# Will this change to a Trainium2 kernel pass its check?

The kernel runs 3 model parts in a row (vith, minicpm2, bitnet) on the 8 cores of one Trainium2 chip. It is written with Tile and Bass and kept as a source tree under src/, which a build step joins into one file. The check builds it, runs it in the instruction-level simulator with the race detector on, and compares the outputs with a reference. The source before the change passes.

## The change

~~~diff
--- a/src/bitnet/cache.py
+++ b/src/bitnet/cache.py
@@ -5,8 +5,7 @@
 def load_keys(k, stream):
     tile = k.buf("b_kn")
     src = k.ins["bitnet_k_past"].rearrange("b h s e -> (b h s) e").rearrange("(g p i) e -> p g i e", p=P, i=RUN)
-    half = PAIRS // RUN // 2
-    stream.fill(tile, [(tile[:, s, :, :], src[:, s, :, :]) for s in (slice(0, half), slice(half, PAIRS // RUN))])
+    stream.fill(tile, [(tile[:], src)])
 def load_values(k, stream):
     tile = k.buf("b_vn")
     src = k.ins["bitnet_v_past"].rearrange("b h (c i) e -> i c (b h) e", i=RUN)
--- a/src/bitnet/plan.py
+++ b/src/bitnet/plan.py
@@ -7,12 +7,12 @@
 SHARDS |= {f"bitnet_{n}": (ALL, None, None, None) for n in ("k_past", "v_past")}
 VECTORS = [("bitnet_g_a", c.TILES, P)]
 LOADS = [
-    Load("b_wqkv", "bitnet_w_q", pieces=2, cols=(0, Q_OWN)),
+    Load("b_wqkv", "bitnet_w_q", cols=(0, Q_OWN)),
     Load("b_wqkv", "bitnet_w_k", cols=(Q_OWN, Q_OWN + KV_OWN)),
     Load("b_wqkv", "bitnet_w_v", cols=(Q_OWN + KV_OWN, Q_OWN + 2 * KV_OWN)),
-    Load("b_wo", "bitnet_w_o", pieces=2),
-    Load("b_wg", "bitnet_w_gate", "(p k) n -> p k n", pieces=2),
-    Load("b_wu", "bitnet_w_up", "(p k) n -> p k n", pieces=2),
+    Load("b_wo", "bitnet_w_o"),
+    Load("b_wg", "bitnet_w_gate", "(p k) n -> p k n"),
+    Load("b_wu", "bitnet_w_up", "(p k) n -> p k n"),
 ]
 def plan(a):
     a.buf("b_kn", (P, PAIRS // 4, 4, c.HD), BF16, "v_attn", "v_ffnA")
--- a/src/common/stream.py
+++ b/src/common/stream.py
@@ -1,25 +1,29 @@
 from dataclasses import dataclass
-from src.common.dims import P
+from src.common.dims import P, size
 from src.common.order import wait_for
-RING = 6
+RING = 2
+PIECE = 256 * 1024
+DEPTH = 3
 @dataclass
 class Load:
     buf: str
     src: str
     layout: str = "(k p) n -> p k n"
     p: int = P
-    pieces: int = 1
     cols: tuple = ()
 class Stream:
     def __init__(self, k):
         self.k, self.n = k, 0
         self.sems = [k.tc.alloc_semaphore(f"stream{i}") for i in range(RING)]
     def fill(self, tile, copies, after=None):
-        sem = self.sems[self.n % RING]
+        sem, sync = self.sems[self.n % RING], self.k.nc.sync
         self.n += 1
-        with self.k.tc.tile_critical(name=f"load{self.n}", done={(sem, 16 * len(copies)): [tile[:]]}) as section:
-            for dst, src in copies:
-                self.k.nc.sync.dma_start(out=dst, in_=src).then_inc(sem, 16)
+        pieces = [p for dst, src in copies for p in split(dst, src)]
+        with self.k.tc.tile_critical(name=f"load{self.n}", done={(sem, 16 * len(pieces)): [tile[:]]}) as section:
+            for i, (dst, src) in enumerate(pieces):
+                if i >= DEPTH:
+                    sync.wait_ge(sem, 16 * (i - DEPTH + 1))
+                sync.dma_start(out=dst, in_=src).then_inc(sem, 16)
         if after is not None:
             wait_for(self.k, section, after, "this load must not compete with the exchange before")
     def issue(self, loads, gate=False):
@@ -28,12 +32,16 @@
             tile, copies = self.k.buf(buf), []
             for load in (x for x in loads if x.buf == buf):
                 src = self.k.ins[load.src].rearrange(load.layout, p=load.p)
-                n = src.shape[1]
                 a, b = load.cols or (0, src.shape[2])
-                for i in range(load.pieces):
-                    lo, hi = n * i // load.pieces, n * (i + 1) // load.pieces
-                    copies.append((tile[: load.p, lo:hi, a:b], src[:, lo:hi, :]))
+                copies.append((tile[: load.p, :, a:b], src))
             self.fill(tile, copies, after)
+def split(dst, src):
+    total = size(dst.dtype)
+    for d in dst.shape:
+        total *= d
+    k, n = dst.shape[1], -(-total // PIECE)
+    step = max(1, k // n)
+    return [(dst[:, i : min(i + step, k)], src[:, i : min(i + step, k)]) for i in range(0, k, step)]
 def burst(k, name, tile, copies, engine):
     sem = k.tc.alloc_semaphore(name)
     with k.tc.tile_critical(name=name, done={(sem, 16 * len(copies)): [tile[:]]}):
--- a/src/minicpm2/plan.py
+++ b/src/minicpm2/plan.py
@@ -11,10 +11,10 @@
     Load("m_wqkv", "minicpm2_w_q", cols=(0, Q)),
     Load("m_wqkv", "minicpm2_w_k", cols=(Q, Q + K)),
     Load("m_wqkv", "minicpm2_w_v", cols=(Q + K, Q + 2 * K)),
-    Load("m_wo", "minicpm2_w_o", "(p k) n -> p k n", pieces=6),
-    Load("m_wg", "minicpm2_w_gate", pieces=2),
-    Load("m_wu", "minicpm2_w_up", pieces=2),
-    Load("m_wdown", "minicpm2_w_down", p=c.FF_P, pieces=2),
+    Load("m_wo", "minicpm2_w_o", "(p k) n -> p k n"),
+    Load("m_wg", "minicpm2_w_gate"),
+    Load("m_wu", "minicpm2_w_up"),
+    Load("m_wdown", "minicpm2_w_down", p=c.FF_P),
 ]
 PHASES = {"A": ("v_ffnB", "m_qkvA", "m_qkvB", "m_ffnA", "m_ffnB"), "B": ("m_qkvA", "m_qkvB", "m_ffnA", "m_ffnB", "b_qkv")}
 def plan(a):
--- a/src/vith/plan.py
+++ b/src/vith/plan.py
@@ -21,9 +21,9 @@
     Load("v_wv", "vith_w_v", "(p k) n -> p k n"),
 ]
 LOADS = [
-    Load("v_wo", "vith_w_o", "(p k) n -> p k n", pieces=5),
-    Load("v_wup", "vith_w_up", pieces=2),
-    Load("v_wdown", "vith_w_down", pieces=2),
+    Load("v_wo", "vith_w_o", "(p k) n -> p k n"),
+    Load("v_wup", "vith_w_up"),
+    Load("v_wdown", "vith_w_down"),
 ]
 def plan(a):
     a.buf("v_x", (P, CHUNKS, c.D), BF16, "start", "v_qkv")
~~~

## Review

The change cuts RING from 6 to 2 semaphores, splits loads into pieces with 256 KiB as the target size, and makes the sync queue wait within a load on partial counts. The first question is how src/common/stream.py stands before the change: who waits on each ring semaphore, and whether any clear or rebase of its count is written there.

~~~text
$ cat -n src/common/stream.py | sed -n '1,60p'
1	from dataclasses import dataclass
2	from src.common.dims import P
3	from src.common.order import wait_for
4	RING = 6
5	@dataclass
6	class Load:
7	    buf: str
8	    src: str
9	    layout: str = "(k p) n -> p k n"
10	    p: int = P
11	    pieces: int = 1
12	    cols: tuple = ()
13	class Stream:
14	    def __init__(self, k):
15	        self.k, self.n = k, 0
16	        self.sems = [k.tc.alloc_semaphore(f"stream{i}") for i in range(RING)]
17	    def fill(self, tile, copies, after=None):
18	        sem = self.sems[self.n % RING]
19	        self.n += 1
20	        with self.k.tc.tile_critical(name=f"load{self.n}", done={(sem, 16 * len(copies)): [tile[:]]}) as section:
21	            for dst, src in copies:
22	                self.k.nc.sync.dma_start(out=dst, in_=src).then_inc(sem, 16)
23	        if after is not None:
24	            wait_for(self.k, section, after, "this load must not compete with the exchange before")
25	    def issue(self, loads, gate=False):
26	        after = self.k.latest if gate else None
27	        for buf in dict.fromkeys(load.buf for load in loads):
28	            tile, copies = self.k.buf(buf), []
29	            for load in (x for x in loads if x.buf == buf):
30	                src = self.k.ins[load.src].rearrange(load.layout, p=load.p)
31	                n = src.shape[1]
32	                a, b = load.cols or (0, src.shape[2])
33	                for i in range(load.pieces):
34	                    lo, hi = n * i // load.pieces, n * (i + 1) // load.pieces
35	                    copies.append((tile[: load.p, lo:hi, a:b], src[:, lo:hi, :]))
36	            self.fill(tile, copies, after)
37	def burst(k, name, tile, copies, engine):
38	    sem = k.tc.alloc_semaphore(name)
39	    with k.tc.tile_critical(name=name, done={(sem, 16 * len(copies)): [tile[:]]}):
40	        for dst, src in copies:
41	            engine.dma_start(out=dst, in_=src).then_inc(sem, 16)
~~~

Both fill and burst raise a section's semaphore by 16 per copy and name its final count in done; the lines show no clear or rebase. Hazards opened: ring reuse after two loads, partial waits with several copies in flight, a blocked sync queue, pieces that miss part of a tile. Where does lib/concourse handle tile_critical and its done counts?

~~~text
$ grep -rnE 'tile_critical|done_sems|\bdone\b ?[:=]|def wait_ge|semaphore race|sem.*race' lib/concourse
(library or docs, not printed)
~~~

The search pointed to the definition of tile_critical with done at line 849 of lib/concourse/tile_rust.pyi. The rules for that argument decide the ring hazard. What do these lines say about counts, reuse of a semaphore by a later section, waits inside a section, and clears of the semaphore?

~~~text
$ cat -n lib/concourse/tile_rust.pyi | sed -n '845,912p'
(library or docs, not printed)
~~~

The partial waits in fill depend on how a DMA raises its semaphore. Where does docs/ speak of DMA completion order, of increments by 16, and of a wait on a partial count?

~~~text
$ grep -rnE 'partial|by 16|16 (times|queues|engines|DMA)|different increments|semaphore race|in order|done=' docs
(library or docs, not printed)
~~~

The stub showed the signature of tile_critical without rules. The docs search pointed to lines 118 to 160 of docs/trainium-docs/programming-models/02-tile.md for done sections, and to line 150 of 05-dma-engines.md for how one DMA raises a semaphore in parts. What do the section rules say about shared semaphores, and about a wait inside the body?

~~~text
$ cat -n docs/trainium-docs/programming-models/02-tile.md | sed -n '114,166p'
(library or docs, not printed)
~~~

Lines 147 and 157 showed that a listed semaphore may be shared: counts run from the entry, the entry count is added to a body wait_ge, and an increment waits for the count of the section before. That orders ring reuse. What must the kernel itself do in a done section, in particular about partial waits while several copies run?

~~~text
$ cat -n docs/trainium-docs/programming-models/02-tile.md | sed -n '166,200p'
(library or docs, not printed)
~~~

Lines 157 and 169 showed that ring reuse is counted by Tile, while order within a body is left to the kernel. The lines did not settle a partial wait with three copies in flight. Where does lib/concourse decide whether a wait met by increments of several DMAs on one semaphore is refused as a race?

~~~text
$ grep -rnE '(ambiguous|different|other|which|several|in.flight|unordered|racy|race|concurrent).{0,60}(increment|semaphore)|(increment|semaphore).{0,60}(ambiguous|unordered|racy|race|concurrent)' lib/concourse/bass_interp.py
(library or docs, not printed)
~~~

Line 2868 of the interpreter named a race-detector replay ahead of the semaphore increment; the lines found did not show a rule for partial waits. Which other file under lib holds the detector's rule for a wait whose value increments of different, unordered DMAs can reach?

~~~text
$ grep -rnE '[Ss]emaphore race|SemaphoreRace|class .*Race|race.{0,40}wait_ge|wait.{0,60}(different|unordered|racing|concurrent|any of).{0,30}(increment|inc)|[Ii]ncrement.{0,60}(not ordered|unordered|different order|any order)' lib/concourse
(library or docs, not printed)
~~~

The search pointed to SemaphoreRace at line 42 and RaceDetector at line 112 of lib/concourse/race_detector.pyi. The hazard is the wait before the fourth piece, with three earlier pieces outstanding on one semaphore. What do these lines state about the condition for SemaphoreRace, and about increments and waits?

~~~text
$ cat -n lib/concourse/race_detector.pyi | sed -n '36,115p'
(library or docs, not printed)
~~~

The stub of race_detector.pyi gives no condition for SemaphoreRace, so that question stays open. The changed fill also needs size from src.common.dims, and the piece counts follow from tile shapes. Where does src define size, the weight tiles and the dimensions, and where are fill, issue and wait_for used?

~~~text
$ grep -rnE 'def size|\.fill\(|stream\.issue|Stream\(|def wait_for|a\.buf\("(b_kn|b_vn|b_wqkv|b_wo|b_wg|b_wu|m_w[a-z]+|v_w[a-z]+)|buf\("(v|m|b)_w|^(P|PAIRS|D|HD|FF|Q|K|FF_P|FF_OWN|Q_OWN|KV_OWN|TILES|CHUNKS|RUN)\b.*=|manual_schedule' src
src/main.py:29:        stack.enter_context(tc.manual_schedule())
src/minicpm2/config.py:4:Q, K = C.COLS, C.HD
src/minicpm2/plan.py:25:    a.buf("m_wqkv", (P, c.TILES, Q + 2 * K), BF16, "v_attn", "m_qkvB")
src/minicpm2/plan.py:26:    a.buf("m_wo", (P, c.TILES, c.D), BF16, "v_attn", "m_ffnA")
src/minicpm2/plan.py:27:    a.buf("m_wg", (P, c.TILES, c.FF_TILES * c.FF_P), BF16, "v_ffnA", "m_ffnB")
src/minicpm2/plan.py:28:    a.buf("m_wu", (P, c.TILES, c.FF_TILES * c.FF_P), BF16, "v_ffnA", "m_ffnB")
src/minicpm2/plan.py:29:    a.buf("m_wdown", (c.FF_P, c.FF_TILES, c.D), BF16, "v_ffnA", "m_ffnB")
src/minicpm2/ffn.py:23:    yield from down.partial(k, c, k.buf(f"m_hid{g.name}"), k.buf("m_wdown"), part)
src/minicpm2/out_proj.py:7:    yield from residual.project(k, c, mix, k.buf("m_wo"), k.buf(f"m_mixT{g.name}"), k.buf(f"m_x{g.name}")[:], k.buf(f"m_x1{g.name}")[:])
src/minicpm2/qkv.py:9:    nc, w, hg, kk = k.nc, k.buf("m_wqkv"), box(k, f"{g.name}0", CORES, c.TILES, g.mine), k.buf("m_kk")
src/minicpm2/qkv.py:22:    nc, w, hg = k.nc, k.buf("m_wqkv"), box(k, f"{g.name}0", CORES, c.TILES, g.mine)
src/schedule.py:39:    stream = Stream(k)
src/schedule.py:50:    stream.issue(v_plan.QKV_LOADS)
src/schedule.py:63:    stream.issue(v_plan.LOADS)
src/schedule.py:73:    stream.issue(m_plan.LOADS[:4])
src/schedule.py:82:    loads = [(2 + i, call(stream.issue, [load], True), 0) for i, load in enumerate(m_plan.LOADS[4:])]
src/schedule.py:87:    run(weave(qkv, (1, call(stream.issue, b_plan.LOADS[:3], True), 0)))
src/schedule.py:94:    ffn = [(2, m_out_proj.project(k, B), 0), *spread(second, 3), (9, call(stream.issue, b_plan.LOADS[3:4], True), 0)]
src/schedule.py:95:    ffn += [(10, call(v_handover.store, k), 0), (11, call(stream.issue, b_plan.LOADS[4:5], True), 0)]
src/schedule.py:103:    stream.issue(b_plan.LOADS[5:], True)
src/common/dims.py:2:P = 128
src/common/dims.py:10:CHUNKS = 4
src/common/dims.py:13:def size(dtype):
src/common/stream.py:36:            self.fill(tile, copies, after)
src/common/order.py:2:def wait_for(k, later, earlier, reason):
src/vith/plan.py:38:    a.buf("v_wo", (P, c.TILES, c.D), BF16, "start", "v_out")
src/vith/plan.py:39:    a.buf("v_wup", (P, c.TILES, c.FF_TILES * P), BF16, "start", "v_ffnB")
src/vith/plan.py:40:    a.buf("v_wdown", (P, c.FF_TILES, c.D), BF16, "start", "v_ffnB")
src/vith/ffn.py:12:        k.latest = accumulate(nc, acc, [(k.buf("v_wup")[:, i, cols], by_owner(h, i)) for i in range(c.TILES)])
src/vith/ffn.py:18:    yield from down.partial(k, c, k.buf(f"v_hid{g.name}"), k.buf("v_wdown"), part)
src/vith/out_proj.py:7:    yield from residual.project(k, c, mix, k.buf("v_wo"), k.buf(f"v_mixT{g.name}"), k.buf(f"v_x{g.name}")[:], k.buf(f"v_x1{g.name}")[:])
src/vith/qkv.py:21:        pairs = [(hT[:, i, rows], k.buf("v_wv")[:, i, :]) for i in range(c.TILES)]
src/bitnet/config.py:9:PAIRS = SEQ * KV
src/bitnet/config.py:10:Q_OWN, KV_OWN = C.D // CORES, KV * C.HD // CORES
src/bitnet/config.py:11:FF_OWN = 3456 // CORES
src/bitnet/plan.py:18:    a.buf("b_kn", (P, PAIRS // 4, 4, c.HD), BF16, "v_attn", "v_ffnA")
src/bitnet/plan.py:20:    a.buf("b_vn", (PAST, PAIRS, c.HD), BF16, "m_qkvB", "b_attn")
src/bitnet/plan.py:21:    a.buf("b_wqkv", (P, c.TILES, Q_OWN + 2 * KV_OWN), BF16, "m_qkvA", "b_qkv")
src/bitnet/plan.py:22:    a.buf("b_wo", (P, c.TILES, Q_OWN), BF16, "m_ffnA", "b_out")
src/bitnet/plan.py:23:    a.buf("b_wg", (P, c.TILES, FF_OWN), BF16, "m_ffnA2", "b_ffn")
(50 lines in all)
~~~

The grep placed manual_schedule at src/main.py line 29, size at line 13 of src/common/dims.py, and the listed stream.issue calls in src/schedule.py. The count rule for outstanding pieces is still open. Where do the docs treat several DMAs in flight on one semaphore and a wait below their total?

~~~text
$ grep -rnE '(same|one|single|share[sd]?|per) (a |one )?(DMA )?semaphore|SemaphoreRace|race detector.{0,80}(semaphore|DMA)|which (DMA|transfer)|below (the|their) total|intermediate (value|count)' docs/trainium-docs
(library or docs, not printed)
~~~

Line 152 of docs/trainium-docs/engines/05-dma-engines.md showed that with two DMAs in flight on one semaphore a wait for a count of one can pass early by the other's part. What do the lines around it add on the order of DMAs of one queue and on what the simulator refuses?

~~~text
$ cat -n docs/trainium-docs/engines/05-dma-engines.md | sed -n '128,165p'
(library or docs, not printed)
~~~

Lines 149 to 152 of 05-dma-engines.md showed that one DMA raises its semaphore in parts, and that a wait for one DMA's count can pass on another's increments. They did not show what the simulator refuses. Ring reuse is ordered by the section rule; exact piece counts, the body of size and the detector's rule remain unread. Does the check stop at the partial wait?

## Verdict

1. The change makes split cut loads into pieces, puts a wait_ge before the fourth and later pieces, and cuts RING from 6 to 2. Before, src/common/stream.py lines 20 to 22 issued copies with no wait_ge written in the body, and done listed the total.
2. Ring reuse: 02-tile.md lines 147 and 157 count from the section's entry, and an increment waits for the previous section's count. This closes reuse of a semaphore by a later load.
3. Blocked queue: each new wait counts pieces issued earlier on nc.sync in the same body, so it does not wait for a later instruction. Deadlock is unlikely; the gates in src/schedule.py were not followed.
4. Coverage and memory: split ranges over the whole second dimension, and done still lists the full count and whole tile. No buffer line changes. The body of size in src/common/dims.py was not read.
5. The weightiest risk is the wait for 16 with pieces 0, 1 and 2 in flight on one semaphore. By 05-dma-engines.md lines 149 to 152, parts of pieces 1 and 2 can meet it before piece 0 has landed. Later waits are alike. m_wo was cut in six before and likely exceeds three pieces now.
6. The data would survive, since readers wait for the total, but the detector likely refuses the wait. Its rule was not seen, so this is weighed as open.

Forecast: semaphore race.

## The check

~~~text
tile_stack_vith_minicpm2_bitnet.py: 48 modules, 1491 lines
E   concourse.bass_interp.WorkerRaceCondition: Worker process crashed during simulation: 1 (exit code 1), 2 (exit code 1), 3 (exit code 1), 4 (exit code 1), 5 (exit code 1), 6 (exit code 1), 7 (exit code 1), 8 (exit code 1)
E   Worker 1 raised bass_rust.SemaphoreRace: SP (I-299) waits for semaphore $102 stream1 >= 48, which can be met by SP (I-295) (incremented it to 48) and also by SP (I-297) (incremented it to 80): on hardware the wait may pass after either.
E   (The other workers' errors are in this exception's `raised`, and on stderr.)
1 failed
~~~

## Finding the cause

The check answered that it stops at a SemaphoreRace: I-299 on SP waits for stream1 >= 48, which I-295 and I-297 can meet with counts of 48 and 80. What does check.log add on I-299, I-295, I-297 and the load they belong to?

~~~text
$ grep -rnE 'I-29[0-9]|stream[01]|load[0-9]+|SemaphoreRace|stream\.py' check.log
29:bass_rust.SemaphoreRace: SP (I-299) waits for semaphore $102 stream1 >= 48, which can be met by SP (I-295) (incremented it to 48) and also by SP (I-297) (incremented it to 80): on hardware the wait may pass after either.
43:bass_rust.SemaphoreRace: SP (I-299) waits for semaphore $102 stream1 >= 48, which can be met by SP (I-295) (incremented it to 48) and also by SP (I-297) (incremented it to 80): on hardware the wait may pass after either.
57:bass_rust.SemaphoreRace: SP (I-299) waits for semaphore $102 stream1 >= 48, which can be met by SP (I-295) (incremented it to 48) and also by SP (I-297) (incremented it to 80): on hardware the wait may pass after either.
71:bass_rust.SemaphoreRace: SP (I-299) waits for semaphore $102 stream1 >= 48, which can be met by SP (I-295) (incremented it to 48) and also by SP (I-297) (incremented it to 80): on hardware the wait may pass after either.
85:bass_rust.SemaphoreRace: SP (I-299) waits for semaphore $102 stream1 >= 48, which can be met by SP (I-295) (incremented it to 48) and also by SP (I-297) (incremented it to 80): on hardware the wait may pass after either.
99:bass_rust.SemaphoreRace: SP (I-299) waits for semaphore $102 stream1 >= 48, which can be met by SP (I-295) (incremented it to 48) and also by SP (I-297) (incremented it to 80): on hardware the wait may pass after either.
113:bass_rust.SemaphoreRace: SP (I-299) waits for semaphore $102 stream1 >= 48, which can be met by SP (I-295) (incremented it to 48) and also by SP (I-297) (incremented it to 80): on hardware the wait may pass after either.
127:bass_rust.SemaphoreRace: SP (I-299) waits for semaphore $102 stream1 >= 48, which can be met by SP (I-295) (incremented it to 48) and also by SP (I-297) (incremented it to 80): on hardware the wait may pass after either.
142:E   Worker 1 raised bass_rust.SemaphoreRace: SP (I-299) waits for semaphore $102 stream1 >= 48, which can be met by SP (I-295) (incremented it to 48) and also by SP (I-297) (incremented it to 80): on hardware the wait may pass after either.
~~~

check.log repeats that message and in these lines names neither a load nor a source line. A base of 32 on stream1 would make 48 the first partial count of a later load. Which loads does src/vith/plan.py list first, and with what shapes, so that piece counts can be derived?

~~~text
$ cat -n src/vith/plan.py | sed -n '1,45p'
1	from src.common.dims import BF16, CHUNKS, CORES, F32, P
2	from src.common.groups import GROUPS
3	from src.common.stream import Load
4	from src.vith.config import C as c
5	ALL = ("core_a", "core_b", "hbm")
6	SHARDS = {f"vith_{n}": (None, ALL) for n in ("w_q", "w_k", "w_v", "w_up")}
7	SHARDS |= {f"vith_{n}": (ALL,) for n in ("b_q", "b_k", "b_v", "b_up")}
8	SHARDS["vith_w_down"] = (ALL, None)
9	VECTORS = [
10	    ("vith_b_q", c.HEADS, c.HD),
11	    ("vith_b_k", c.HEADS, c.HD),
12	    ("vith_b_o", c.TILES, P),
13	    ("vith_g_m", c.TILES, P),
14	    ("vith_b_m", c.TILES, P),
15	    ("vith_b_up", c.FF_TILES, P),
16	    ("vith_b_down", c.TILES, P),
17	]
18	QKV_LOADS = [
19	    Load("v_wk", "vith_w_k", "(p k) n -> p k n"),
20	    Load("v_wq", "vith_w_q", "(p k) n -> p k n"),
21	    Load("v_wv", "vith_w_v", "(p k) n -> p k n"),
22	]
23	LOADS = [
24	    Load("v_wo", "vith_w_o", "(p k) n -> p k n"),
25	    Load("v_wup", "vith_w_up"),
26	    Load("v_wdown", "vith_w_down"),
27	]
28	def plan(a):
29	    a.buf("v_x", (P, CHUNKS, c.D), BF16, "start", "v_qkv")
30	    a.buf("v_h", (P, CHUNKS, c.D), BF16, "start", "v_qkv")
31	    a.buf("v_hT", (P, c.TILES, c.T), BF16, "start", "v_qkv")
32	    a.buf("v_gb", (P, 2, c.TILES), BF16, "start", "v_qkv")
33	    a.buf("v_gb32", (P, 2, c.TILES), F32, "start", "v_qkv")
34	    a.buf("v_bq", (P, c.HEADS), F32, "start", "v_qkv")
35	    a.buf("v_bv", (1, c.COLS), BF16, "start", "v_qkv")
36	    for w in ("v_wq", "v_wk", "v_wv"):
37	        a.buf(w, (P, c.TILES, c.COLS), BF16, "start", "v_qkv")
38	    a.buf("v_wo", (P, c.TILES, c.D), BF16, "start", "v_out")
39	    a.buf("v_wup", (P, c.TILES, c.FF_TILES * P), BF16, "start", "v_ffnB")
40	    a.buf("v_wdown", (P, c.FF_TILES, c.D), BF16, "start", "v_ffnB")
41	    a.buf("v_qT", (c.HD, c.HEADS, c.T), BF16, "v_qkv", "v_attn")
42	    a.buf("v_kT", (c.HD, c.HEADS, c.T), BF16, "v_qkv", "v_attn")
43	    a.buf("v_v", (P, CHUNKS, c.COLS), BF16, "v_qkv", "v_attn")
44	    for g in GROUPS:
45	        n, ffn, after = g.mine, f"v_ffn{g.name}", {"A": "v_ffnB", "B": "m_qkvA"}[g.name]
~~~

Lines 19 to 24 of src/vith/plan.py put v_wk, v_wq, v_wv and then v_wo in order. Their tiles are sized by c.TILES, c.COLS and c.D. Which values does src/vith/config.py set for these?

~~~text
$ grep -rnE . src/vith/config.py
1:from src.common.layer import Layer
2:C = Layer("vith", T=512, D=1280, HEADS=2, HD=80, FF_P=128, FF_TILES=5, EPS=1e-6, SCALE=0.111803399)
~~~

The question here is what lines 1 to 30 of src/common/dims.py define for size and for the shared widths used by the tiles of src/vith/plan.py.

~~~text
$ cat -n src/common/dims.py | sed -n '1,30p'
1	from concourse import mybir
2	P = 128
3	CORES = 8
4	WORLD = [list(range(CORES))]
5	F32 = mybir.dt.float32
6	BF16 = mybir.dt.bfloat16
7	ALU = mybir.AluOpType
8	ACT = mybir.ActivationFunctionType
9	AX = mybir.AxisListType
10	CHUNKS = 4
11	OWN = 16
12	BANK_F32 = 512
13	def size(dtype):
14	    return 4 if dtype == F32 else 2
~~~

The vith layer has D=1280, HEADS=2 and HD=80, P is 128, and size returns 2 bytes for BF16. COLS and TILES come from Layer, which was not shown in those lines. Where does src/common/layer.py define TILES and COLS?

~~~text
$ grep -rnE 'TILES|COLS|stream\.fill|load_keys|load_values' src/common/layer.py
10:    FF_TILES: int
15:    def TILES(self):
18:    def COLS(self):
~~~

Lines 15 and 18 of src/common/layer.py open TILES and COLS without showing the returned values. Which expressions do they return, so that the piece counts of v_wq and v_wo can be fixed?

~~~text
$ cat -n src/common/layer.py | sed -n '1,24p'
1	from dataclasses import dataclass
2	@dataclass(frozen=True)
3	class Layer:
4	    name: str
5	    T: int
6	    D: int
7	    HEADS: int
8	    HD: int
9	    FF_P: int
10	    FF_TILES: int
11	    EPS: float
12	    SCALE: float
13	    Y_SCALE: float = 1.0
14	    @property
15	    def TILES(self):
16	        return self.D // 128
17	    @property
18	    def COLS(self):
19	        return self.HEADS * self.HD
~~~

TILES is D // 128 = 10 and COLS is 2 * 80 = 160, so v_wq is 409600 bytes, two pieces, 32 counts; v_wo is 3276800 bytes, cut into 10 pieces. What order of loads does src/schedule.py give, and does another fill take a ring slot before v_wo?

~~~text
$ cat -n src/schedule.py | sed -n '36,106p'
36	DRAM = {"y0": (V.T, V.D), "y1": (M.T, M.D), "y2": (N.T, N.D)}
37	SENDS = 25
38	def program(k, stack):
39	    stream = Stream(k)
40	    vith_start(k, stream)
41	    k.wire = Wire(k, stack, SENDS, DRAM)
42	    keys = vith_middle(k, stream)
43	    vith_to_minicpm2(k, stream, keys)
44	    minicpm2_to_bitnet(k, stream)
45	    bitnet(k, stream)
46	def vith_start(k, stream):
47	    pid = k.nc.gpsimd.partition_id()
48	    v_norm_in.load(k)
49	    v_norm_in.load_gains(k)
50	    stream.issue(v_plan.QKV_LOADS)
51	    v_norm_in.load_bias(k)
52	    vectors.load(k)
53	    consts.make(k)
54	    v_norm_in.normalize(k, 0)
55	    v_norm_in.normalize_on_act(k, 1)
56	    v_norm_in.load_own_rows(k, pid)
57	    v_norm_in.prepare(k)
58	    v_norm_in.turn(k, A)
59	    v_norm_in.normalize(k, 2)
60	    vectors.turn(k)
61	    v_qkv.prepare(k)
62	    v_norm_in.normalize(k, 3)
63	    stream.issue(v_plan.LOADS)
64	    m_rope.load(k)
65	    b_rope.load(k)
66	    b_out_proj.load_gain(k)
67	    run(v_qkv.run(k, A))
68	    v_norm_in.turn(k, B)
69	    small = chain(*(call(v_norm_in.turn_own_rows, k, g) for g in (A, B)), m_rope.make(k), call(b_rope.make, k))
70	    run(weave(v_qkv.run(k, B), *spread(small, 2)))
71	def vith_middle(k, stream):
72	    b_cache.load_keys(k, stream)
73	    stream.issue(m_plan.LOADS[:4])
74	    run(v_attention.run(k))
75	    keys = b_cache.turn_keys(k)
76	    run(v_out_proj.project(k, A))
77	    run(weave(v_out_proj.normalize(k, A), *spread(keys, 1, times=3)))
78	    run(v_out_proj.project(k, B))
79	    run(weave(v_out_proj.normalize(k, B), *spread(keys, 1, times=3)))
80	    return keys
81	def vith_to_minicpm2(k, stream, keys):
82	    loads = [(2 + i, call(stream.issue, [load], True), 0) for i, load in enumerate(m_plan.LOADS[4:])]
83	    run(weave(v_ffn.run(k, A), *spread(keys, 1, times=9), *loads))
84	    first = chain(call(v_handover.finish, k, A), m_norm_in.run(k, A))
85	    run(weave(v_ffn.run(k, B), *spread(first, 5)))
86	    qkv = chain(m_qkv.heads(k, A), call(v_handover.finish, k, B))
87	    run(weave(qkv, (1, call(stream.issue, b_plan.LOADS[:3], True), 0)))
88	    run(weave(m_attention.run(k, A), *spread(m_norm_in.run(k, B), 1), (3, v_handover.rows(k, A), 0)))
89	def minicpm2_to_bitnet(k, stream):
90	    run(weave(m_qkv.heads(k, B), (1, call(b_cache.load_values, k, stream), 0)))
91	    run(m_out_proj.project(k, A))
92	    run(weave(m_attention.run(k, B), *spread(m_out_proj.normalize(k, A), 1), (6, v_handover.rows(k, B), 0)))
93	    second = m_out_proj.normalize(k, B)
94	    ffn = [(2, m_out_proj.project(k, B), 0), *spread(second, 3), (9, call(stream.issue, b_plan.LOADS[3:4], True), 0)]
95	    ffn += [(10, call(v_handover.store, k), 0), (11, call(stream.issue, b_plan.LOADS[4:5], True), 0)]
96	    run(weave(m_ffn.run(k, A), *ffn))
97	    first = chain(call(m_handover.finish, k, A), b_norm_in.run(k))
98	    ffn = [*spread(first, 5, times=4), (8, m_handover.turn_rows(k, A), 0), (9, call(b_norm_in.send_rows, k), 0)]
99	    ffn += [(10, chain(call(b_norm_in.in_order, k), call(b_qkv.run, k), call(b_qkv.send, k)), 0)]
100	    run(weave(m_ffn.run(k, B), *ffn))
101	def bitnet(k, stream):
102	    m_handover.send_rows(k, A)
103	    stream.issue(b_plan.LOADS[5:], True)
104	    b_attention.run(k)
105	    b_attention.send(k)
106	    m_handover.finish(k, B)
~~~

Lines 50 and 63 of src/schedule.py issue v_wk, v_wq, v_wv, then v_wo; no other stream fill stands between them there, so v_wq and v_wo likely share stream1. The patch gives each of the three pieces in flight a semaphore of its own; with RING 2 that makes six. Does the check then pass?

The message names SP's wait for stream1 >= 48, which I-295 (to 48) and I-297 (to 80) can meet. In src/schedule.py lines 50 and 63, v_wq is the second load and v_wo the fourth, so with RING = 2 both use stream1. v_wq holds 128 * 10 * 160 * 2 = 409600 bytes, two pieces, which leaves 32. v_wo holds 128 * 10 * 1280 * 2 = 3276800 bytes, ten pieces; its first three raise the count to 48, 64 and 80. Before the fourth, sync.wait_ge(sem, 16 * (i - DEPTH + 1)) asks for 32 + 16 = 48. Three copies are then in flight on one semaphore, so parts of the later ones can fill that count. The added wait_ge in fill set this off; the old fill had no wait in its body, and done listed the total.

~~~diff
--- a/src/common/stream.py
+++ b/src/common/stream.py
@@ -14,15 +14,17 @@
 class Stream:
     def __init__(self, k):
         self.k, self.n = k, 0
-        self.sems = [k.tc.alloc_semaphore(f"stream{i}") for i in range(RING)]
+        self.sems = [[k.tc.alloc_semaphore(f"stream{i}_{j}") for j in range(DEPTH)] for i in range(RING)]
     def fill(self, tile, copies, after=None):
-        sem, sync = self.sems[self.n % RING], self.k.nc.sync
+        sems, sync = self.sems[self.n % RING], self.k.nc.sync
         self.n += 1
         pieces = [p for dst, src in copies for p in split(dst, src)]
-        with self.k.tc.tile_critical(name=f"load{self.n}", done={(sem, 16 * len(pieces)): [tile[:]]}) as section:
+        done = {(sem, 16 * len(pieces[i::DEPTH])): [tile[:]] for i, sem in enumerate(sems[: len(pieces)])}
+        with self.k.tc.tile_critical(name=f"load{self.n}", done=done) as section:
             for i, (dst, src) in enumerate(pieces):
+                sem = sems[i % DEPTH]
                 if i >= DEPTH:
-                    sync.wait_ge(sem, 16 * (i - DEPTH + 1))
+                    sync.wait_ge(sem, 16 * (i // DEPTH))
                 sync.dma_start(out=dst, in_=src).then_inc(sem, 16)
         if after is not None:
             wait_for(self.k, section, after, "this load must not compete with the exchange before")
~~~

The check likely passes. Each wait counts one piece in flight on its semaphore, so the count it asks for means that this piece has landed. Readers wait for the totals of the listed semaphores. The split, the depth of three and the ring of two remain; a later wait could still show another fault.

~~~text
tile_stack_vith_minicpm2_bitnet.py: 48 modules, 1493 lines
Relative error of output 0 in the simulator: 3.507e-03
Relative error of output 1 in the simulator: 3.944e-03
Relative error of output 2 in the simulator: 6.907e-03
1 passed
~~~

The fix was run again with one part left out at a time (lines of the changed kernel):
- src/common/stream.py:17: needed; without it: E   TypeError: 'bass_rust.SemaphoreHandle' object is not subscriptable
- src/common/stream.py:19: needed; without it: E   NameError: name 'sems' is not defined
- src/common/stream.py:22: needed; without it: E   UnboundLocalError: cannot access local variable 'sem' where it is not associated with a value
- src/common/stream.py:24: needed; without it: E   NameError: name 'sem' is not defined
- src/common/stream.py:25: needed; without it: E   concourse.bass_interp.DeadlockException: Deadlock detected!

## Why

In the changed `fill` of src/common/stream.py, the pieces of a load shared one ring semaphore: three were issued, and `sync.wait_ge` before the fourth asked for one piece's count. The run stopped with SemaphoreRace: SP's wait for stream1 >= 48 could be met by I-295 (to 48) or I-297 (to 80). The message names no load; the counts fit `v_wo`, after the two pieces of `v_wq` had left 32 on stream1. With three semaphores per ring entry and matching wait counts, and RING, DEPTH and the splitting kept, the check passed.

In these runs, a wait for part of the count of a load's copies in flight on one semaphore failed, while waits for the count of all copies that the load had issued on that semaphore up to then held.

Read before the verdict: src/common/stream.py:1-60, lib/concourse/tile_rust.pyi:845-912, docs/trainium-docs/programming-models/02-tile.md:114-166, docs/trainium-docs/programming-models/02-tile.md:166-200, lib/concourse/race_detector.pyi:36-115, docs/trainium-docs/engines/05-dma-engines.md:128-165.
